# Will this change to a Trainium2 kernel pass its check?

The kernel runs 4 model parts in a row (lintf, samvit, mingru, tinystar) on the 8 cores of one Trainium2 chip. It is written with Tile and Bass and kept as a source tree under src/, which a build step joins into one file. The check builds it, runs it in the instruction-level simulator with the race detector on, and compares the outputs with a reference. The source before the change passes.

## The change

~~~diff
--- a/src/common/exchange.py
+++ b/src/common/exchange.py
@@ -30,7 +30,39 @@
     return _broadcast(p, name, every, mine, ready, repeat=pattern)
 def scatter(p, name, out, mine, ready, pattern="R p S f -> S p R f", **sizes):
     return _broadcast(p, name, out, mine, ready, rearrange=pattern, sizes=sizes or None)
-def swap(p, *sends):
+def probe_n(r):
+    return bin(get_dma_mask_from_physical(logical_to_physical_core_id(r), logical_to_physical_core_id(0))).count("1")
+def probes(p, name, marks):
+    sems = [[p.tc.alloc_semaphore(f"{name}{i}_{r}", fresh=True) for r in range(8)] for i in range(len(marks))]
+    out = p.tc.alloc_semaphore(f"{name}_out", fresh=True)
+    buf = p.nc.dram_tensor("probe_" + name, [len(marks), 8, 64], p.t("ident").dtype)[:, :, :]
+    return sems, out, buf, marks
+def probe_arm(p, arm, pr):
+    sems, out, buf, marks = pr
+    pool = p.nc.gpsimd
+    rank = arm.logical % 8
+    here, there = (logical_to_physical_core_id(k) for k in (arm.logical, arm.logical - rank))
+    first, mask = CoreAddress.from_physical(there), get_dma_mask_from_physical(here, there)
+    n = bin(mask).count("1")
+    for i, m in enumerate(marks):
+        for x in flat(m):
+            pool.wait_ge(x.sem, x.count)
+        pool.remote_dma(buf[i, rank : rank + 1, :], p.t("ident")[0:1, 0:64], remote_sem=sems[i][rank], local_sem=out, pid=first.pnc, routing_id=first.rid, dma_engine_mask=mask)
+        for r in range(8):
+            if rank or r == rank:
+                add = probe_n(r) - (n if rank == 0 and r == 0 else 0)
+                if add:
+                    pool.nop().then_inc(sems[i][r], add)
+        if n < 16:
+            pool.nop().then_inc(out, 16 - n)
+def probe_wait(p, pr, i, order):
+    sems, out, buf, marks = pr
+    for r in order:
+        p.nc.sync.wait_ge(sems[i][r], probe_n(r))
+def probe_end(p, pr):
+    sems, out, buf, marks = pr
+    p.foreign += [(out, 16 * len(marks), p.t("ident"))]
+def swap(p, *sends, probe=None):
     ends = [_semaphores(p, name) for name, *_ in sends]
     pool = p.nc.gpsimd
     for arm in pool.switch_core_id(n=CORES_PER_NODE):
@@ -39,6 +71,8 @@
             for m in flat(ready):
                 pool.wait_ge(m.sem, m.count)
             pool.remote_dma(theirs, mine, remote_sem=arrived, local_sem=sent, pid=peer.peer_pid, routing_id=peer.peer_routing_id, dma_engine_mask=peer.peer_dma_mask)
+        if probe:
+            probe_arm(p, arm, probe)
     n = bin(peer.peer_dma_mask).count("1")
     return [_track(p, arrived, n, theirs, sent, n, mine, ready) for (arrived, sent), (_, theirs, mine, ready) in zip(ends, sends)]
 def share(p, name, slots, mine, ready):
--- a/src/schedule.py
+++ b/src/schedule.py
@@ -62,9 +62,15 @@
             qk = s_attend.stage(p, l_mlp.output(p, 0, rows), lambda: rest.append(l_mlp.share(p, 1, side, parts[1])))
             folds = m_windows.prepare(p)
             mT = s_scores.stage(p, qk)
-            heads, others = exchange.swap(p, ("heads", t("s.other"), t("s.mT").rearrange("p j r -> p (j r)"), mT), rest[0])
+            p.stream.through("s.up2")
+            pr = exchange.probes(p, "pr", [mT, p.stream.mark("s.up1"), p.stream.mark("s.up2")])
+            heads, others = exchange.swap(p, ("heads", t("s.other"), t("s.mT").rearrange("p j r -> p (j r)"), mT), rest[0], probe=pr)
+            exchange.probe_wait(p, pr, 0, (0, 4, 1, 5, 2, 6, 3, 7))
             p.stream.through("m.wy", after=heads.ready)
             s_mlp.early(p, mT)
+            exchange.probe_wait(p, pr, 1, (0, 4, 1, 5, 2, 6, 3, 7))
+            exchange.probe_wait(p, pr, 2, (0, 4, 1, 5, 2, 6, 3, 7))
+            exchange.probe_end(p, pr)
             p.dve.after(heads.here)
             halves, tails = s_mlp.stage(p, heads)
             p.stream.through("t.kn1", after=halves.ready)
~~~

## Review

The diff adds probe functions to src/common/exchange.py and gives swap a probe argument. This look reads that file around both hunks: how do swap, _semaphores, _track and share set semaphores, counts and waits before the change?

~~~text
$ cat -n src/common/exchange.py | sed -n '1,80p'
1	from concourse.libnrt import CoreAddress, get_dma_mask_from_physical, logical_to_physical_core_id
2	from concourse.replica_groups import get_cc_xor_peer_info
3	from src.common.isa import GROUP
4	from src.common.lanes import Mark
5	CORES_PER_NODE = 128
6	TO_FIRST = 4 * 16 + 4 * 8
7	class Sent:
8	    def __init__(self, here, there, ready):
9	        self.here, self.there, self.ready = here, there, ready
10	def _semaphores(p, name):
11	    return [p.tc.alloc_semaphore(f"{name}_{end}", fresh=True) for end in ("in", "out")]
12	def _track(p, arrived, n, dst, sent, m, src, ready):
13	    p.foreign += [(arrived, n, dst), (sent, m, src)]
14	    return Sent(Mark(sent, m), Mark(arrived, n), flat(ready))
15	def flat(marks):
16	    if isinstance(marks, (list, tuple)):
17	        return [m for part in marks for m in flat(part)]
18	    return [] if marks is None else [marks]
19	def _broadcast(p, name, dst, src, ready, **how):
20	    arrived, sent = _semaphores(p, name)
21	    pool, last = p.nc.gpsimd, flat(ready)
22	    p.pool.after(last[:-1])
23	    if not p.entered:
24	        how["bir_kernel_barrier"], p.entered = GROUP, True
25	    trigger = pool.remote_dma_broadcast_einops(dst, src, remote_sem=arrived, local_sem=sent, **how)
26	    if last:
27	        trigger.wait_op(last[-1].sem, last[-1].count, "sem-ge")
28	    return _track(p, arrived, trigger.ins.remote_sem_inc(), dst, sent, pool.remote_dma_broadcast_local_sem_inc, src, ready)
29	def gather(p, name, every, mine, ready, pattern="R p f -> S p R f"):
30	    return _broadcast(p, name, every, mine, ready, repeat=pattern)
31	def scatter(p, name, out, mine, ready, pattern="R p S f -> S p R f", **sizes):
32	    return _broadcast(p, name, out, mine, ready, rearrange=pattern, sizes=sizes or None)
33	def swap(p, *sends):
34	    ends = [_semaphores(p, name) for name, *_ in sends]
35	    pool = p.nc.gpsimd
36	    for arm in pool.switch_core_id(n=CORES_PER_NODE):
37	        peer = get_cc_xor_peer_info(arm.logical, 4)
38	        for (arrived, sent), (_, theirs, mine, ready) in zip(ends, sends):
39	            for m in flat(ready):
40	                pool.wait_ge(m.sem, m.count)
41	            pool.remote_dma(theirs, mine, remote_sem=arrived, local_sem=sent, pid=peer.peer_pid, routing_id=peer.peer_routing_id, dma_engine_mask=peer.peer_dma_mask)
42	    n = bin(peer.peer_dma_mask).count("1")
43	    return [_track(p, arrived, n, theirs, sent, n, mine, ready) for (arrived, sent), (_, theirs, mine, ready) in zip(ends, sends)]
44	def share(p, name, slots, mine, ready):
45	    ends = [_semaphores(p, f"{name}{k}") for k in range(2)]
46	    pool, sent = p.nc.gpsimd, ends[0][1]
47	    for arm in pool.switch_core_id(n=CORES_PER_NODE):
48	        peer, self_ = get_cc_xor_peer_info(arm.logical, 4), CoreAddress.from_physical(logical_to_physical_core_id(arm.logical))
49	        slot = 1 - arm.logical % 8 // 4
50	        for m in flat(ready):
51	            pool.wait_ge(m.sem, m.count)
52	        for pid, rid, mask in ((peer.peer_pid, peer.peer_routing_id, peer.peer_dma_mask), (self_.pnc, self_.rid, 0xFFFF & ~peer.peer_dma_mask)):
53	            pool.remote_dma(slots[slot], mine, remote_sem=ends[slot][0], local_sem=sent, pid=pid, routing_id=rid, dma_engine_mask=mask)
54	    n = bin(peer.peer_dma_mask).count("1")
55	    p.foreign += [(ends[k][0], n, slots[k]) for k in range(2)] + [(sent, 16, mine)]
56	    return [Mark(end[0], n) for end in ends], Mark(sent, 16)
57	def to_first(p, name, pieces, ready):
58	    arrived, sent = _semaphores(p, name)
59	    pool = p.nc.gpsimd
60	    for arm in pool.switch_core_id(n=CORES_PER_NODE):
61	        rank = arm.logical % 8
62	        here, there = (logical_to_physical_core_id(k) for k in (arm.logical, arm.logical - rank))
63	        first, mask = CoreAddress.from_physical(there), get_dma_mask_from_physical(here, there)
64	        for m in flat(ready):
65	            pool.wait_ge(m.sem, m.count)
66	        for gathered, mine in pieces:
67	            pool.remote_dma(gathered[rank], mine(rank), remote_sem=arrived, local_sem=sent, pid=first.pnc, routing_id=first.rid, dma_engine_mask=mask)
68	        own = len(pieces) * bin(mask).count("1")
69	        if rank:
70	            pool.nop().then_inc(arrived, len(pieces) * TO_FIRST)
71	        if own < len(pieces) * 16:
72	            pool.nop().then_inc(sent, len(pieces) * 16 - own)
73	    for gathered, mine in pieces:
74	        p.foreign += [(arrived, len(pieces) * TO_FIRST, gathered), (sent, len(pieces) * 16, mine(0))]
75	    return Mark(sent, len(pieces) * 16)
~~~

Lines 57-75 show to_first sending to rank 0 with nops on other ranks, the pattern that probe_arm resembles; swap waits on Pool before remote_dma. This look reads the third hunk of the diff, src/schedule.py: what stands before and after the swap, and where are the stream loads called?

~~~text
$ cat -n src/schedule.py | sed -n '24,100p'
24	from src.tinystar import mlp as t_mlp
25	from src.tinystar import plan as t_plan
26	from src.tinystar import query as t_query
27	from src.tinystar import total as t_total
28	PLAN = [*consts.PLAN, *slots.PLAN, *l_plan.PLAN, *s_plan.PLAN, *m_plan.PLAN, *t_plan.PLAN]
29	def fill(p, core):
30	    s_small, s_weights = s_loads.batches(p, core)
31	    m_small, gates, m_wo, m_mlp_weights = m_loads.batches(p)
32	    t_small, keys, values, t_first, t_late = t_loads.batches(p, core)
33	    for small in (s_small, m_small, t_small):
34	        p.stream.park(small)
35	    for batches in (s_weights, gates, keys, m_wo, m_mlp_weights, t_first, values, t_late):
36	        p.stream.add(batches)
37	def run(tc, ins, outs):
38	    with ExitStack() as stack, tc.manual_schedule():
39	        p = Program(tc, ins, outs, PLAN, stack)
40	        t, nc = p.t, p.nc
41	        p.stream.add(l_loads.batches(p))
42	        side = nc.vector.snap(nc.vector.partition_id() // 4)
43	        p.gathered = slots.gathered(p)
44	        with p.section("stack"):
45	            p.stream.through("l.rows2")
46	            core = nc.sync.partition_id()
47	            fill(p, core)
48	            norm.roots(p)
49	            consts.make(p)
50	            nc.gpsimd.remote_dma_hostgen_rebase()
51	            k, mine = l_attend.stage(p)
52	            q, states = l_mix.summed(p, mine)
53	            s_attend.empty(p)
54	            p.stream.unpark("s.vec", "s.rows")
55	            p.stream.through("l.down1", after=states.ready)
56	            parts = l_mlp.stage(p, l_mix.stage(p, k, q, states), lambda: s_attend.ahead(p), lambda: s_attend.prepare(p))
57	            norm.roots(p)
58	            p.dve.after(states.here)
59	            (rows,) = exchange.swap(p, l_mlp.share(p, 0, side, parts[0]))
60	            p.stream.through("s.up1", after=rows.ready)
61	            rest = []
62	            qk = s_attend.stage(p, l_mlp.output(p, 0, rows), lambda: rest.append(l_mlp.share(p, 1, side, parts[1])))
63	            folds = m_windows.prepare(p)
64	            mT = s_scores.stage(p, qk)
65	            heads, others = exchange.swap(p, ("heads", t("s.other"), t("s.mT").rearrange("p j r -> p (j r)"), mT), rest[0])
66	            p.stream.through("m.wy", after=heads.ready)
67	            s_mlp.early(p, mT)
68	            p.dve.after(heads.here)
69	            halves, tails = s_mlp.stage(p, heads)
70	            p.stream.through("t.kn1", after=halves.ready)
71	            ready = m_windows.ahead(p)
72	            piece = m_windows.stage(p, folds, ready, halves.there)
73	            p.act.engine.preload_act_table(FN.Silu)
74	            pieces = exchange.gather(p, "pieces", t("m.pieces"), t("m.piece").rearrange("p k r -> p (k r)"), piece)
75	            p.stream.through("m.wo1", after=[pieces.here, rows.here, others.here])
76	            y0 = l_mlp.output(p, 1, others)
77	            y1 = m_windows.rows(p, tails.there)
78	            t_query.ahead(p)
79	            p.dve.after(p.stream.mark("t.vec")).tensor_scalar(t("t.eighth"), t("t.rows")[0:2, :], 0.125, None, ALU.mult)
80	            t_keys.turn(p, range(0, 5), (4, 5, 6, 7))
81	            warm.spin(p, 1, 2)
82	            g = m_scan.stage(p, pieces, ready)
83	            norm.roots(p)
84	            trail = exchange.scatter(p, "trail", t("m.gT"), t("m.g"), g)
85	            p.stream.through("t.down", after=trail.ready)
86	            own = lambda rank: t("l.y")[:, 1 - rank // 4, :]
87	            exchange.to_first(p, "y0", [(slots.by_rank(p.gathered["y0"]), own)], y0)
88	            m_mlp.early(p, y1)
89	            t_keys.turn(p, range(5, 12), (3, 4, 5, 6))
90	            warm.spin(p, 1, 1)
91	            y2 = m_mlp.stage(p, trail)
92	            t_query.prepare(p, pieces.here)
93	            q, k, hT = t_query.stage(p, y2)
94	            outs = [(slots.by_fours(p.gathered[name]), lambda rank, name=name: t("m." + name)) for name in ("y1", "y2")]
95	            mT = t_attend.stage(p, q, k, hT, lambda: exchange.to_first(p, "y1y2", outs, [y1, m_mlp.output(p)]))
96	            h2 = t_mlp.project(p, mT)
97	            h2s = exchange.gather(p, "h2s", t("t.h2s"), t("t.h2T").rearrange("p k r -> p (k r)"), h2)
98	            for name in ("y1", "y2"):
99	                p.foreign += [(m.sem, m.count, p.gathered[name]) for m in h2s.ready]
100	            t_mlp.rows(p)
~~~

The diff calls p.stream.through, p.stream.mark and p.nc.sync.wait_ge, sends from t("ident"), adds to p.foreign and names the loads s.up1 and s.up2. This look asks, over src/, which lines define the stream, the weights s.up1 and s.up2, ident and p.foreign.

~~~text
$ grep -rnE 'def through|def mark|s\.up[0-9]|s\.up|ident"|\.foreign|class Stream|nc\.sync|dram_tensor|m\.wy' src
src/tinystar/query.py:14:    pool.tensor_copy(t("t.swap")[:, 0:64], t("ident")[:, 64:128])
src/tinystar/query.py:15:    pool.tensor_copy(t("t.swap")[:, 64:128], t("ident")[:, 0:64])
src/tinystar/query.py:64:            m = (lane if b == seqs[-1] else lane.quiet).matmul(out, t("ident")[:B, b : b + 1], t("t.vnew"), start=True, stop=True)
src/tinystar/total.py:6:    m = chain(p, out, [(t("ident")[:n, :n], t("t.shares")[:, r, :]) for r in range(8)], [shares.there, bank.free])
src/tinystar/attend.py:15:    ones = t("ident")[0:1, 0:1].to_broadcast([1, 128])
src/tinystar/attend.py:30:        k = (lane if j == 5 else lane.quiet).transpose(dst[:, j, :], t("t.pr")[:, g, j % 2, a : a + 128], t("ident"))
src/tinystar/attend.py:51:        k = (lane if g == 2 else lane.quiet).transpose(dst[:, 128 * g : 128 * g + 128], t("t.mix")[:, g, :], t("ident"))
src/tinystar/keys.py:11:            m = (lane if i == 2 else lane.quiet).transpose(dst[:, i * 128 : i * 128 + 128], src, t("ident"))
src/samvit/mlp.py:18:        steps = [(t("ident"), x[:, C.CHUNKS[c]]), bias_row(p, t("s.rows"), C.ROW_O, cols, 128)]
src/samvit/mlp.py:49:    hid = up_gelu(p, t("s.hid"), t("s.h2T"), t("s.up"), t("s.cols"), C.BIAS_UP, (1, 7, 0), h2, [p.stream.mark("s.up0", "s.up1", "s.up2")] * 3, units=hidden(12), order=ORDER)
src/samvit/plan.py:19:        ("s.up", (128, 6, 1536), BF16),
src/samvit/scores.py:29:        k = (lane if j == 2 else lane.quiet).transpose(dst[:, j, :], t("s.pr")[:, par, j, :], t("ident"))
src/samvit/loads.py:23:        *[Batch(f"s.up{c}", pieces(t("s.up"), up, 2 * c, 2 * c + 2)) for c in range(3)],
src/schedule.py:46:            core = nc.sync.partition_id()
src/schedule.py:60:            p.stream.through("s.up1", after=rows.ready)
src/schedule.py:66:            p.stream.through("m.wy", after=heads.ready)
src/schedule.py:99:                p.foreign += [(m.sem, m.count, p.gathered[name]) for m in h2s.ready]
src/common/mm.py:13:    return (p.t("ident")[:n, i : i + 1].to_broadcast([n, rows]), stack[:n, cols])
src/common/mm.py:16:    return (stack[:n, cols], p.t("ident")[:n, i : i + 1].to_broadcast([n, rows]))
src/common/slots.py:18:    return {n: p.nc.dram_tensor("gathered_" + n, list(s), BF16)[:, :] for n, s in OUTPUTS.items()}
src/common/turn.py:6:    ident = p.t("ident")[:rows, :rows]
src/common/warm.py:2:    ident = p.t("ident")
src/common/outputs.py:3:    p.nc.sync.dma_start(out=long(out), in_=long(gathered))
src/common/stream.py:8:class Stream:
src/common/stream.py:18:    def through(self, name, after=None):
src/common/stream.py:33:                self.nc.sync.wait_ge(mark.sem, mark.count)
src/common/stream.py:43:        if engine is self.nc.sync:
src/common/stream.py:52:            self.nc.sync.wait_ge(oldest.sem, oldest.count)
src/common/stream.py:54:    def mark(self, *names):
src/common/consts.py:6:    ("ident", (128, 128), BF16),
src/common/consts.py:15:    pool, ident, flip = p.pool, p.t("ident"), p.t("flip")
src/common/vectors.py:37:        m = (lane_ if i == len(todo) - 1 else lane_.quiet).transpose(dst[:, at : at + rows], stack[:, s], p.t("ident")[:rows, :rows])
src/common/thin.py:58:        m = (lane if k == tiles - 1 else lane.quiet).transpose(dst[:, tile(k)], src[:, k, :], p.t("ident"))
src/common/exchange.py:13:    p.foreign += [(arrived, n, dst), (sent, m, src)]
src/common/exchange.py:55:    p.foreign += [(ends[k][0], n, slots[k]) for k in range(2)] + [(sent, 16, mine)]
src/common/exchange.py:74:        p.foreign += [(arrived, len(pieces) * TO_FIRST, gathered), (sent, len(pieces) * 16, mine(0))]
src/common/program.py:34:            self.foreign = []
src/common/program.py:37:            for sem, count, ap in self.foreign:
src/mingru/windows.py:8:    t, ident = p.t, p.t("ident")
src/mingru/plan.py:14:        ("m.wy", (128, 4, 128), BF16),
(43 lines in all)
~~~

schedule.py lines 60 and 66 put through("s.up1") before the swap of line 65 and through("m.wy") behind heads.ready. The grep points to src/common/stream.py lines 8-54. What do through and mark do on nc.sync, and what does the wait at lines 33 and 52 stand for?

~~~text
$ cat -n src/common/stream.py | sed -n '1,70p'
1	from src.common.isa import F32
2	from src.common.lanes import Mark
3	RING = 32
4	IN_FLIGHT = 4_000_000
5	class Batch:
6	    def __init__(self, name, loads, queue="sync"):
7	        self.name, self.loads, self.queue = name, loads, queue
8	class Stream:
9	    def __init__(self, program):
10	        self.nc = program.nc
11	        self.ring = [program.tc.alloc_semaphore(f"load{i}") for i in range(RING)]
12	        self.order, self.issued, self.parked = [], 0, {}
13	        self.begin()
14	    def begin(self):
15	        self.count, self.live, self.done, self.flying = [0] * RING, {}, [], []
16	    def add(self, batches):
17	        self.order += batches
18	    def through(self, name, after=None):
19	        self.hold(after)
20	        while True:
21	            batch = self.order.pop(0)
22	            self.issue(batch)
23	            if batch.name == name:
24	                return
25	    def park(self, batches):
26	        self.parked |= {b.name: b for b in batches}
27	    def unpark(self, *names):
28	        for name in names:
29	            self.issue(self.parked.pop(name))
30	    def hold(self, marks):
31	        for mark in marks if isinstance(marks, list) else [marks]:
32	            if mark is not None:
33	                self.nc.sync.wait_ge(mark.sem, mark.count)
34	    def issue(self, batch):
35	        self.live[batch.name] = self.load(batch.loads, getattr(self.nc, batch.queue))
36	    def load(self, loads, engine):
37	        slot = self.issued % RING
38	        self.issued += 1
39	        if self.count[slot]:
40	            engine.wait_ge(self.ring[slot], self.count[slot])
41	        self.count[slot] += 16 * len(loads)
42	        mark = Mark(self.ring[slot], self.count[slot])
43	        if engine is self.nc.sync:
44	            self.make_room(sum(size_of(dst) for dst, _ in loads), mark)
45	        for dst, src in loads:
46	            engine.dma_start(out=dst, in_=src).then_inc(self.ring[slot], 16)
47	        self.done += [(mark, dst) for dst, _ in loads]
48	        return mark
49	    def make_room(self, size, mark):
50	        while self.flying and sum(n for n, _ in self.flying) + size > IN_FLIGHT:
51	            _, oldest = self.flying.pop(0)
52	            self.nc.sync.wait_ge(oldest.sem, oldest.count)
53	        self.flying.append((size, mark))
54	    def mark(self, *names):
55	        return [self.live.get(n) for n in names]
56	    def finish(self, done):
57	        for mark, ap in self.done:
58	            t = ap.tensor
59	            done.setdefault((mark.sem, mark.count), []).append(t[tuple(slice(None) for _ in t.shape)])
60	def size_of(ap):
61	    n = 4 if ap.dtype == F32 else 2
62	    for k in ap.shape:
63	        n *= k
64	    return n
~~~

The grep shows src/common/program.py lines 34-37 making and looping over p.foreign. This look asks how each entry is used at the end of a section, which matters for the entry that probe_end adds with t("ident").

~~~text
$ cat -n src/common/program.py | sed -n '1,70p'
1	from contextlib import contextmanager
2	from src.common.arena import Arena
3	from src.common.lanes import EPOCH, Lane
4	from src.common.stream import Stream
5	class Bank:
6	    def __init__(self, ap):
7	        self.ap, self.free = ap, None
8	class Program:
9	    def __init__(self, tc, ins, outs, plan, stack):
10	        self.tc, self.nc = tc, tc.nc
11	        nc = tc.nc
12	        self.ins = {k: v[tuple(slice(None) for _ in v.shape)] for k, v in ins.items()}
13	        self.outs = [v[:, :] for v in outs]
14	        engines = dict(pe=nc.tensor, act=nc.scalar, dve=nc.vector, pool=nc.gpsimd)
15	        self.lanes = {k: Lane(k, e, tc.alloc_semaphore("lane_" + k)) for k, e in engines.items()}
16	        self.pe, self.act, self.dve, self.pool = (self.lanes[k] for k in engines)
17	        self.arena = Arena(tc, plan, stack)
18	        self.pairs = self.arena.pairs
19	        self.bank = [Bank(self.pairs[i // 2][:, i % 2, :]) for i in range(8)]
20	        self.stream = Stream(self)
21	        self.entered = False
22	    def t(self, name):
23	        return self.arena.ap(name)
24	    @contextmanager
25	    def section(self, name):
26	        done = {}
27	        EPOCH[0] += 1
28	        with self.tc.tile_critical(name=name, done=done):
29	            for lane in self.lanes.values():
30	                lane.begin()
31	            for bank in self.bank:
32	                bank.free = None
33	            self.stream.begin()
34	            self.foreign = []
35	            yield
36	            self.stream.finish(done)
37	            for sem, count, ap in self.foreign:
38	                done.setdefault((sem, count), []).append(whole(ap))
39	            for lane in self.lanes.values():
40	                assert lane.covered, f"{name}: the last instructions of {lane.name} raise nothing"
41	                if lane.count:
42	                    done.setdefault((lane.sem, lane.count), []).extend(whole(a) for a in lane.touched.values())
43	def whole(ap):
44	    t = ap.tensor
45	    return t[tuple(slice(None) for _ in t.shape)]
~~~

stream.py lines 18-24 and 33 show through issues batches in order, and hold waits only where after is given; so the new through("s.up2") has no wait from hold, though load and make_room can still make sync wait (lines 40 and 52), and s.up2 moves ahead of heads.ready. Which batches follow s.up1 in src/samvit/loads.py, named by the grep at line 23, and what bytes do they fill?

~~~text
$ cat -n src/samvit/loads.py | sed -n '1,45p'
1	from concourse import bass
2	from src.common.stream import Batch
3	from src.common.vectors import column_load, pieces, tall_loads, tiled, wide_loads
4	from src.samvit import config as C
5	def batches(p, core):
6	    i, t = (lambda n: p.ins["samvit_" + n]), p.t
7	    half = core // 4
8	    halves = i("w_o").rearrange("(a k p) n -> a p k n", a=2, p=128)
9	    pick = lambda a: halves[bass.ds(a, 1), :, :, :].rearrange("a p k n -> (a p) k n")
10	    up, down = tiled(i("w_up")), tiled(i("w_down"))
11	    w = lambda name, src: Batch("s." + name, list(zip((t("s." + name)[:, 0:4, :], t("s." + name)[:, 4:6, :]), tiled(i(src), joined=True))))
12	    small = [
13	        Batch("s.vec", wide_loads([i(n) for n in C.WIDE], t("s.wide")) + tall_loads([i(n) for n in C.TALL], t("s.tall")) + [column_load(i("b_up"), t("s.bup"))]),
14	        Batch("s.rows", wide_loads([i(n) for n in C.ROWS], t("s.rows"))),
15	    ]
16	    return small, [
17	        Batch("s.hank", [(t("s.hank")[0:32, :, :], bass.AP(i("pos_bias").tensor, 384, [[1, 32], [1023, 6], [1, 224]]))]),
18	        w("wq", "w_q"),
19	        w("wk", "w_k"),
20	        w("wv", "w_v"),
21	        Batch("s.own", pieces(t("s.own"), pick(half), 0, 3)),
22	        Batch("s.far", pieces(t("s.far"), pick(1 - half), 0, 3)),
23	        *[Batch(f"s.up{c}", pieces(t("s.up"), up, 2 * c, 2 * c + 2)) for c in range(3)],
24	        *[Batch(f"s.down{c}", pieces(t("s.down"), down, 4 * c, 4 * c + 4, 2)) for c in range(3)],
25	    ]
~~~

The grep shows src/samvit/plan.py line 19 placing s.up with 128 by 6 by 1536 BF16. Since s.up2 is now issued earlier, at which bytes does the plan put s.up, and from where is it live?

~~~text
$ cat -n src/samvit/plan.py | sed -n '1,60p'
1	from src.common.arena import pack
2	from src.common.isa import BF16, F32
3	FIRST, A, M = "l_attend", "s_attend", "s_mlp"
4	PLAN = [
5	    *pack("const", 7360, (FIRST, M), [
6	        ("s.wide", (4, 768), BF16),
7	        ("s.tall", (6, 128), BF16),
8	        ("s.cols", (128, 66), F32),
9	        ("s.bup", (128, 12), BF16),
10	        ("s.rows", (3, 768), BF16),
11	        ("s.half", (3, 768), BF16),
12	    ]),
13	    *pack("w2", 0, (FIRST, M), [
14	        ("s.wq", (128, 6, 384), BF16),
15	        ("s.wk", (128, 6, 384), BF16),
16	        ("s.wv", (128, 6, 384), BF16),
17	        ("s.own", (128, 3, 768), BF16),
18	        ("s.far", (128, 3, 768), BF16),
19	        ("s.up", (128, 6, 1536), BF16),
20	        ("s.down", (128, 12, 768), BF16),
21	    ]),
22	    *pack("w4", 18432, (FIRST, A), [("s.hank", (128, 6, 224), BF16)]),
23	    *pack("act", 0, (A, M), [
24	        ("s.xn", (128, 768), BF16),
25	        ("s.mT", (128, 3, 128), BF16),
26	    ]),
27	    *pack("act", 4096, (A, M), [
28	        ("s.hT", (128, 6, 128), BF16),
29	        ("s.qT", (128, 3, 128), BF16),
30	        ("s.kT", (128, 3, 128), BF16),
31	        ("s.v", (128, 6, 64), BF16),
32	        ("s.top", (128, 2, 3), F32),
33	        ("s.pr", (128, 2, 3, 128), BF16),
34	        ("s.prT", (128, 2, 3, 128), BF16),
35	    ]),
36	    *pack("act", 11392, (A, A), [
37	        ("s.shifted", (128, 3, 128), F32),
38	        ("s.inverse", (128, 3, 128), F32),
39	    ]),
40	    *pack("act", 11392, (M, M), [
41	        ("s.xh", (128, 768), F32),
42	        ("s.h2T", (128, 6, 128), BF16),
43	        ("s.hid", (128, 12, 128), BF16),
44	        ("s.part", (128, 768), BF16),
45	    ]),
46	]
~~~

plan.py lines 13-21 give s.up bytes 23040 to 41472 of w2, live from l_attend. Hazards: s.up2 overwriting a live tile, 25 semaphores, Pool or sync blocking, remote_dma on one row, ident unwritten, buf made after the rebase in schedule.py line 50. Where does lib/concourse define remote_dma, the rebase and alloc_semaphore?

~~~text
$ grep -rnE 'def (remote_dma|remote_dma_hostgen_rebase|_remote_dma\w*|alloc_semaphore|switch_core_id|get_dma_mask_from_physical|tile_critical|dram_tensor|nop)\b' lib/concourse
(library or docs, not printed)
~~~

The grep pointed to lib/concourse/bass_core_rust.pyi lines 242 and 329 for remote_dma and the rebase, among others. This look reads there: what does remote_dma demand of shapes, destination and engine mask, and how much does each semaphore rise?

~~~text
$ cat -n lib/concourse/bass_core_rust.pyi | sed -n '240,319p'
(library or docs, not printed)
~~~

The stubs at lines 242-254 give remote_dma's arguments, not its rules on rows, engines or DRAM, and did not show the rebase's rules. This look searches docs/ for them: what do the pages say of the engine mask, of small transfers, and of what a critical section's done must list (probe_end lists ident, not buf)?

~~~text
$ grep -rnE 'remote_dma\b|dma_engine_mask|hostgen_rebase|done=|local_sem|fresh=True|num_engines|per engine' docs
(library or docs, not printed)
~~~

The grep pointed to docs/trainium-docs/programming-models/02-tile.md lines 118-160, where done's rules stand, and 05-dma-engines.md; no row rule for remote_dma showed. probe_end lists out with ident, but neither sems nor buf. What does a section do with semaphores and DRAM tensors left out of done, and can a race or refusal follow?

~~~text
$ cat -n docs/trainium-docs/programming-models/02-tile.md | sed -n '116,168p'
(library or docs, not printed)
~~~

For a section with done=, 02-tile.md line 160 lets the drains stand, with a warning, when a tensor that the context writes is left out, and has any access to a tensor which the body writes but done= omits wait for all earlier work; by line 161 the build stops where it can count that the body falls short of the largest listed value. By these lines buf's omission is no refusal by itself. The earlier grep also pointed to lib/concourse/tile.py line 1108. What does remote_dma there require of shapes, of a one-row transfer and of the mask's count?

~~~text
$ cat -n lib/concourse/tile.py | sed -n '1106,1170p'
(library or docs, not printed)
~~~

The tile.py lines do not show remote_dma's rule for a one-row transfer; for the fused form of a Tile collective, lines 1156-1157 give each write_sem of a transfer one increment per engine in that transfer's mask. Counts and sync order close on read lines; one-row acceptance, w2's other tiles, ident's write order and the rebase stay open. Does the changed kernel pass the check?

## Verdict

1. The change issues s.up2 before heads.ready and adds three one-row probes per core to rank 0, waited for on sync. Before, through("m.wy", after=heads.ready) put s.up2 behind mT.
2. Early s.up2: samvit/plan.py lines 13-21 keep s.up live from l_attend, and s.up0 and s.up1 already load the same tile after rows.ready. Other plans' w2 tiles were not read; open, likely harmless.
3. Blocking: sync issues s.up2 (stream.py lines 18-24) before any probe wait, and Pool sends heads before the probes. No cycle shows.
4. Counts: probe_n(r) takes its mask in the same direction as to_first (exchange.py lines 62-63). On rank 0, sems[i][r] gets core r's DMA alone; elsewhere a nop adds probe_n(r). out gets n + (16 - n) = 16 per probe, 3 * 16 = 48 for three marks, as listed. Reading core 0's own mask as giving probe_n(0) makes the added nop zero.
5. Omitted buf: by 02-tile.md line 160 the drains stay, with a warning, if buf counts as a tensor that the context writes. Each row of buf has one writer.
6. Open: ident's write ordered before Pool's DMA likely through the work ahead of mT (scores.py line 29 transposes s.pr with ident); the one-row transfer and a DRAM tensor made after the rebase of schedule.py line 50 were not settled. The one-row transfer weighs most; likely accepted.

Forecast: passes.

## The check

~~~text
tile_stack_lintf_samvit_mingru_tinystar.py: 46 modules, 1769 lines
Relative error of output 0 in the simulator: 3.418e-03
Relative error of output 1 in the simulator: 4.466e-03
Relative error of output 2 in the simulator: 5.445e-03
Relative error of output 3 in the simulator: 6.453e-03
1 passed
~~~

## What the pass rests on

The verdict's result shows the changed kernel passes, without showing why. The diff has sync wait for eight semaphores per probe on each core, while remote_dma goes to rank 0. If the nops keep a semaphore only for the core's own rank, does the run stop, and where?

probe_wait makes sync on each core wait for sems[i][r] for eight ranks, but the probe's remote_dma raises them on rank 0. On ranks 1 to 7 the nops of probe_arm stand in for those arrivals, under the test "rank or r == rank". With "r == rank" alone, such a core raises its own rank's semaphore and nothing raises sems[0][0], named pr0_0, the first in the order. Sync should then stop there, ahead of through("m.wy"), so the weights behind it never load: a deadlock of the run.

~~~diff
--- a/src/common/exchange.py
+++ b/src/common/exchange.py
@@ -49,7 +49,7 @@
             pool.wait_ge(x.sem, x.count)
         pool.remote_dma(buf[i, rank : rank + 1, :], p.t("ident")[0:1, 0:64], remote_sem=sems[i][rank], local_sem=out, pid=first.pnc, routing_id=first.rid, dma_engine_mask=mask)
         for r in range(8):
-            if rank or r == rank:
+            if r == rank:
                 add = probe_n(r) - (n if rank == 0 and r == 0 else 0)
                 if add:
                     pool.nop().then_inc(sems[i][r], add)
~~~

Likely a deadlock of the run in the simulator: sync on ranks 1 to 7, workers 2 to 8, should wait for semaphore pr0_0, which should stay at 0; the build itself likely succeeds.

~~~text
tile_stack_lintf_samvit_mingru_tinystar.py: 46 modules, 1769 lines
E   concourse.bass_interp.DeadlockException: Deadlock detected!
Core 6 deadlocked waiting for Sem147 (pr0_0), sem=0 is_ge 16 in I-3798
Core 6 deadlocked waiting for Sem103 (lane_dve), sem=53 is_ge 54 in I-4052
Core 6 deadlocked waiting for Sem101 (lane_pe), sem=69 is_ge 70 in I-4048
Core 6 deadlocked waiting for Sem129 (load24), sem=0 is_ge 32 in I-4022
Core 6 deadlocked waiting for Sem101 (lane_pe), sem=69 is_ge 72 in I-4089
(cores stuck: [0, 1, 2, 3, 4, 5, 6, 7]; every core's waits and its program are in check.log)
1 failed
~~~

## Why

In src/common/exchange.py, probe_arm sends one row per core and probe to rank 0, while probe_wait makes sync on every core wait for eight semaphores per probe. On ranks 1 to 7, pool.nop().then_inc raises each of the eight by probe_n(r), in place of arrivals that go to rank 0. With these nops kept only for a core's own rank, the run deadlocked: core 6 waited for pr0_0 at 0, needing 16, and all eight cores were stuck. The runs do not isolate the earlier s.up2 load, the one-row transfer or the late probe buffer. To carry away: where to_first and probe_arm sent to rank 0 alone, the versions that passed raised the arrival semaphores on the other ranks with nops, and the version that dropped part of probe_arm's nops deadlocked.

Read before the verdict: src/common/exchange.py:1-80, src/schedule.py:24-100, src/common/stream.py:1-70, src/common/program.py:1-70, src/samvit/loads.py:1-45, src/samvit/plan.py:1-60, lib/concourse/bass_core_rust.pyi:240-319, docs/trainium-docs/programming-models/02-tile.md:116-168, lib/concourse/tile.py:1106-1170.
